# Will this change to a Trainium2 kernel pass its check?

The kernel runs 3 model parts in a row (gemma1b, dsv2, olmo1) on the 8 cores of one Trainium2 chip. It is written with Tile and Bass and kept as a source tree under src/, which a build step joins into one file. The check builds it, runs it in the instruction-level simulator with the race detector on, and compares the outputs with a reference. The source before the change passes.

## The change

~~~diff
--- a/src/common/stream.py
+++ b/src/common/stream.py
@@ -22,8 +22,8 @@
     def run(self, batches):
         for loads in batches:
             self.batch(*loads)
-def columns(tensor, source, count, dst=None):
+def pieces(tensor, source, cuts, dst=None):
     dst = tensor[:] if dst is None else dst
-    step = source.shape[2] // count
-    return [(tensor, source[:, :, at : at + step], dst[:, :, at : at + step]) for at in range(0, source.shape[2], step)]
+    edges = [0, *cuts, source.shape[1]]
+    return [(tensor, source[:, a:z, :], dst[:, a:z, :]) for a, z in zip(edges, edges[1:])]
 
--- a/src/dsv2/ffn.py
+++ b/src/dsv2/ffn.py
@@ -25,9 +25,9 @@
 def first(env, m):
     nc, b = env.nc, env.banks
     with env.lanes.section("dsv2.ffn", [m.hall2, m.gate, m.up, m.down, m.act, m.hida, m.hidb, m.parta, *b[:7]]) as s:
-        nc.gpsimd.memset(m.hida[:, 5, :], 0.0)
-        clear = s.pool.up(nc.gpsimd.memset(m.hidb[:, 5, :], 0.0))
-        nc.vector.wait_ge(s.pool.sem, clear)
+        nc.vector.memset(m.hida[:, 5, :], 0.0)
+        clear = s.dve.up(nc.vector.memset(m.hidb[:, 5, :], 0.0))
+        nc.vector.wait_ge(s.dve.sem, clear)
         ready = _lift(nc, s, m, b[0:3], TILES_ROWS, m.hida, 0, FIRST, env.stream.tick)
         nc.scalar.preload_act_table_set(LOG_EXP)
         _lower(nc, s, m, b[3:7], range(TILES), m.hida, m.parta, ready, 8 * FIRST)
--- a/src/dsv2/layer.py
+++ b/src/dsv2/layer.py
@@ -1,8 +1,8 @@
-from src.common.stream import columns
+from src.common.stream import pieces
 def rows(env, name):
     return env.ins["dsv2_" + name].rearrange("(k p) n -> p k n", p=128)
 def attention_loads(env, m):
-    return [[(w, rows(env, name))] for w, name in ((m.wkv, "w_kv"), (m.wq, "w_q"), (m.lift, "w_lift"), (m.wo, "w_o"))]
+    return {name: [(w, rows(env, name))] for w, name in ((m.wkv, "w_kv"), (m.wq, "w_q"), (m.lift, "w_lift"), (m.wo, "w_o"))}
 def pack(env, m):
     nc = env.nc
     with env.lanes.section("dsv2.pack", [m.wq, m.wkv, m.wqr, m.wkr]) as s:
@@ -12,10 +12,8 @@
         s.pool.up(nc.gpsimd.tensor_copy(m.wqr[:].rearrange("p k (h e) -> p k h e", h=2), q))
 def lift_loads(env, m):
     body = lambda t: t[:, : 16 * 684].rearrange("p (k n) -> p k n", k=16)
-    return [[(m.gate, rows(env, "w_gate"), body(m.gate))], columns(m.up, rows(env, "w_up"), 2, body(m.up))]
+    return [*pieces(m.gate, rows(env, "w_gate"), (4, 8, 12), body(m.gate)), (m.up, rows(env, "w_up"), body(m.up))]
 def lower_loads(env, m):
     down = env.ins["dsv2_w_down"]
-    body = down[:640, :].rearrange("(k p) n -> p k n", p=128)
-    parts = [*columns(m.down, body, 4, m.down[:, :5, :]), (m.down, down[640:, :], m.down[:44, 5, :])]
-    return [parts[:2], parts[2:]]
+    return [(m.down, down[:640, :].rearrange("(k p) n -> p k n", p=128), m.down[:, :5, :]), (m.down, down[640:, :], m.down[:44, 5, :])]
 
--- a/src/dsv2/plan.py
+++ b/src/dsv2/plan.py
@@ -37,7 +37,7 @@
     "hall2": (A + 3328, [128, 8, 16, 32], BF16),
     "act": (A + 34560, [128, 3, 208], F32),
     "hida": (A + 19744, [128, 6, 48], BF16),
-    "hidb": (A + 20736, [128, 6, 208], BF16),
+    "hidb": (A, [128, 6, 208], BF16),
     "parta": (A + 23232, [128, 8, 16, 6], BF16),
     "sumsa": (A + 24768, [128, 8, 16, 6], BF16),
     "partb": (A + 37920, [128, 8, 16, 26], BF16),
--- a/src/gemma1b/layer.py
+++ b/src/gemma1b/layer.py
@@ -1,12 +1,10 @@
-from src.common.stream import columns
 from src.gemma1b.config import HIDDEN_TILES
 def rows(env, name):
     return env.ins["gemma1b_" + name].rearrange("(k p) n -> p k n", p=128)
 def attention_loads(env, m):
     return [[(w, rows(env, name))] for w, name in ((m.wk, "w_k"), (m.wv, "w_v"), (m.wq, "w_q"), (m.wo, "w_o"))]
 def lift_loads(env, m):
-    up = columns(m.up, rows(env, "w_up"), 2)
-    return [[(m.gate, rows(env, "w_gate"))], [up[0]], [up[1]]]
+    return [[(m.gate, rows(env, "w_gate"))], [(m.up, rows(env, "w_up"))]]
 def lower_loads(env, m):
     down = env.ins["gemma1b_w_down"]
     full = len(HIDDEN_TILES) - 1
--- a/src/gemma1b/queries.py
+++ b/src/gemma1b/queries.py
@@ -9,6 +9,8 @@
         for part in range(2):
             for k in range(TILES):
                 last = nc.tensor.matmul(b[5 + part][:, :Q], m.wq[:, k, 128 * part : 128 * part + 128], m.hq[:, :, k, :], start=k == 0, stop=k == TILES - 1)
+                if part + k == 0:
+                    env.stream.tick()
             ready.append(s.pe.up(last))
         lo, hi = b[5][:, :Q], b[6][:, :Q]
         view = lambda ap: ap.rearrange("p (c t) -> p c t", c=8)
--- a/src/olmo1/layer.py
+++ b/src/olmo1/layer.py
@@ -1,11 +1,11 @@
 def loads(env, m):
     rows = lambda name: env.ins["olmo1_" + name].rearrange("(k p) n -> p k n", p=128)
     cache = lambda name: env.ins["olmo1_" + name].rearrange("b h s e -> s (b h) e")
-    wo = rows("w_o")
-    return [[load] for load in (
-        (m.k, cache("k_past")),
-        (m.wq, rows("w_q")), (m.wk, rows("w_k")), (m.wv, rows("w_v")),
-        (m.v, cache("v_past")),
-        (m.wo0, wo[:, 0:8, :]), (m.wo1, wo[:, 8:16, :]),
-    )]
+    k, wo = cache("k_past"), rows("w_o")
+    return {
+        "k0": [(m.k, k[:, :48, :], m.k[:, :48, :])], "k1": [(m.k, k[:, 48:, :], m.k[:, 48:, :])],
+        "qkv": [(m.wq, rows("w_q")), (m.wk, rows("w_k")), (m.wv, rows("w_v"))],
+        "v": [(m.v, cache("v_past"))],
+        "wo": [(m.wo0, wo[:, 0:8, :]), (m.wo1, wo[:, 8:16, :])],
+    }
 
--- a/src/schedule.py
+++ b/src/schedule.py
@@ -41,24 +41,26 @@
     o = env.arena.lay("olmo", o_plan.TABLE)
     t = setup.place(nc, env.arena)
     with tc.manual_schedule():
-        gemma_attention(env, g, t)
-        more = gemma_ffn(env, g, d)
-        dsv2_attention(env, d, g, more)
-        store0 = dsv2_out(env, d, g, o, outs)
+        gemma_attention(env, g, d, t)
+        gemma_ffn(env, g, d)
+        dsv2_attention(env, d, g)
+        dsv2_out(env, d, g, o)
         d_ffn.first(env, d)
         env.stream.gate()
-        env.stream.run(o_layer.loads(env, o)[2:])
-        y1, store1 = tail(env, d, o, outs)
+        more = o_layer.loads(env, o)
+        env.stream.batch(*more["k1"])
+        env.stream.batch(*more["qkv"])
+        store0, y1, store1 = tail(env, g, d, o, outs, more)
         o_output.clear(env, o)
         on_rank0(tc, lambda: (store0(), o_output.residual(env, o, y1), store1()))
         o_output.finish(env, o, outs[2])
-def gemma_attention(env, g, t):
-    nc, tc = env.nc, env.tc
+def gemma_attention(env, g, d, t):
+    nc, tc, stream = env.nc, env.tc, env.stream
     setup.load_first(nc, env.ins, env.c, t)
     pid = nc.sync.partition_id()
     g_entry.load(nc, env.ins, g, pid)
     setup.load_own(nc, env.ins, env.c, t, pid)
-    env.stream.run(g_layer.attention_loads(env, g))
+    stream.run(g_layer.attention_loads(env, g))
     nc.scalar.preload_act_table_set(LOG_EXP)
     with Round(tc, [g.hq[:], g.kvall[:], g.ysums[:], g.hall[:]]) as r:
         setup.fill_first(nc, env.lanes, env.arena, env.c, t)
@@ -69,27 +71,31 @@
         setup.load_rest(nc, env.ins, env.c, t)
         setup.mask(nc, env.lanes, env.c, t)
         g_queries.run(env, g)
-        env.stream.gate()
-        env.stream.run(g_layer.lift_loads(env, g))
+        stream.gate()
+        stream.run(g_layer.lift_loads(env, g))
         g_scores.run(env, g)
         g_mix.run(env, g)
         r.scatter(2, g.yhead[:])
         g_attn_out.run(env, g)
-        env.stream.gate()
-        env.stream.run(g_layer.lower_loads(env, g))
+        stream.gate()
+        more = d_layer.attention_loads(env, d)
+        stream.batch(*more["w_o"], *more["w_lift"])
         r.gather(3, g.h2[:])
         setup.fill_rest(nc, env.lanes, env.arena, env.c, t)
 def gemma_ffn(env, g, d):
+    stream = env.stream
     g_ffn.lift(env, g)
-    env.stream.gate()
-    env.stream.run(d_layer.attention_loads(env, d))
+    stream.gate()
+    stream.run(g_layer.lower_loads(env, g))
+    more = d_layer.attention_loads(env, d)
+    stream.batch(*more["w_kv"])
+    stream.batch(*more["w_q"])
     d_ffn.prepare(env, d)
-    first, *more = d_layer.lift_loads(env, d)
-    env.stream.batch(*first)
+    stream.batch(d_layer.lift_loads(env, d)[0])
     g_ffn.lower(env, g)
-    return more
-def dsv2_attention(env, d, g, more):
-    nc, tc = env.nc, env.tc
+def dsv2_attention(env, d, g):
+    nc, tc, stream = env.nc, env.tc, env.stream
+    more = d_layer.lift_loads(env, d)
     with Round(tc, [g.sumsa[:], d.hall[:], d.latall[:]]) as r:
         r.scatter(0, g.parta[:])
         d_layer.pack(env, d)
@@ -97,8 +103,8 @@
         g_ffn.lift_piece(env, g, 0, 4)
         nc.scalar.preload_act_table_set(LOG_EXP)
         g_fold.run(env, g, second=False)
-        env.stream.gate()
-        env.stream.run(more)
+        stream.gate()
+        stream.batch(*more[1:3])
         d_entry.run(env, d)
         r.gather(1, d.h[:])
         d_latent.run(env, d)
@@ -107,26 +113,25 @@
         g_ffn.lift_piece(env, g, 4, 7)
         nc.scalar.preload_act_table_set(LOG_EXP)
         d_queries.run(env, d)
-        env.stream.gate()
+        stream.gate()
+        stream.batch(*more[3:])
         d_ffn.prepare_lower(env, d)
-        env.stream.run(d_layer.lower_loads(env, d))
+        stream.batch(*d_layer.lower_loads(env, d))
         d_keys.run(env, d)
     d_scores.run(env, d)
     d_mix.run(env, d)
-def dsv2_out(env, d, g, o, outs):
+def dsv2_out(env, d, g, o):
     with Round(env.tc, [d.sums[:], d.hall2[:], g.sumsb[:]]) as r:
         r.scatter(0, d.part[:])
-        env.stream.run(o_layer.loads(env, o)[:1])
         g_ffn.lower_piece(env, g, 0, 9)
         r.scatter(2, g.partb[:])
         d_attn_out.run(env, d)
         env.stream.gate()
-        env.stream.run(o_layer.loads(env, o)[1:2])
+        env.stream.batch(*o_layer.loads(env, o)["k0"])
         r.gather(1, d.h[:])
         o_cache.run(env, o, 0, 48)
         g_fold.run(env, g, second=True)
-    return g_output.run(env, g, outs[0])
-def tail(env, d, o, outs):
+def tail(env, g, d, o, outs, more):
     nc, tc = env.nc, env.tc
     with Round(tc, [d.sumsa[:], o.hall[:], o.mixall[:], d.sumsb[:]]) as r:
         r.scatter(0, d.parta[:])
@@ -134,6 +139,9 @@
         d_ffn.lift_piece(env, d, 0, 2)
         nc.scalar.preload_act_table_set(LOG_EXP)
         d_fold.run(env, d, second=False)
+        env.stream.gate()
+        env.stream.batch(*more["v"])
+        env.stream.batch(*more["wo"])
         o_entry.run(env, o, d.y1t)
         r.gather(1, o.h[:])
         nc.scalar.preload_act_table_set(SILU)
@@ -148,5 +156,6 @@
         r.gather(2, o.mix[:])
         d_fold.run(env, d, second=True)
         o_output.project(env, o)
-    return d_output.run(env, d, outs[1])
+    store0 = g_output.run(env, g, outs[0])
+    return store0, *d_output.run(env, d, outs[1])
 
~~~

## Review

The diff replaces columns by pieces in src/common/stream.py and moves and regroups many loads, and it adds one gate call in tail and one tick call in src/gemma1b/queries.py. What do batch, gate, tick and run do with semaphores, queues and engines?

~~~text
$ cat -n src/common/stream.py | sed -n '1,40p'
1	class Stream:
2	    DEPTH = 8
3	    def __init__(self, tc):
4	        self.tc, self.turn = tc, 0
5	        self.sems = [tc.alloc_semaphore(f"stream{i}") for i in range(self.DEPTH)]
6	        self.pace, self.ticks, self.need = tc.alloc_semaphore("pace"), 0, 0
7	    def tick(self):
8	        self.tc.nc.tensor.nop().then_inc(self.pace, 1)
9	        self.ticks += 1
10	    def gate(self):
11	        self.need = self.ticks
12	    def batch(self, *loads):
13	        sem = self.sems[self.turn % self.DEPTH]
14	        tensors = list({id(load[0]): load[0] for load in loads}.values())
15	        with self.tc.tile_critical(name=f"load{self.turn}", done={(sem, 16 * len(loads)): [t[:] for t in tensors]}):
16	            if self.need:
17	                self.tc.nc.sync.wait_ge(self.pace, self.need)
18	                self.need = 0
19	            for tensor, source, *dst in loads:
20	                self.tc.nc.sync.dma_start(dst[0] if dst else tensor[:], source).then_inc(sem, 16)
21	        self.turn += 1
22	    def run(self, batches):
23	        for loads in batches:
24	            self.batch(*loads)
25	def columns(tensor, source, count, dst=None):
26	    dst = tensor[:] if dst is None else dst
27	    step = source.shape[2] // count
28	    return [(tensor, source[:, :, at : at + step], dst[:, :, at : at + step]) for at in range(0, source.shape[2], step)]
~~~

Lines 13-21 show that a batch is one tile_critical on nc.sync with 16 increments per load on one of eight semaphores, and that after a gate the next batch puts a wait for pace on nc.sync ahead of its loads, if any tick was traced before the gate. Hazards so far: a blocked sync queue, a reused stream semaphore, early overwrites. Following the src/schedule.py hunks: what is the old program order around the moved batches and store0?

~~~text
$ cat -n src/schedule.py | sed -n '30,109p'
30	import src.olmo1.scores as o_scores
31	import src.olmo1.token as o_token
32	from src.common import setup
33	from src.common.consts import GELU, LOG_EXP, SILU
34	from src.common.env import Env
35	from src.common.exchange import Round, on_rank0
36	def run(tc, ins, outs, stack):
37	    nc = tc.nc
38	    env = Env(tc, ins, stack)
39	    g = env.arena.lay("gemma", g_plan.TABLE)
40	    d = env.arena.lay("dsv2", d_plan.TABLE)
41	    o = env.arena.lay("olmo", o_plan.TABLE)
42	    t = setup.place(nc, env.arena)
43	    with tc.manual_schedule():
44	        gemma_attention(env, g, t)
45	        more = gemma_ffn(env, g, d)
46	        dsv2_attention(env, d, g, more)
47	        store0 = dsv2_out(env, d, g, o, outs)
48	        d_ffn.first(env, d)
49	        env.stream.gate()
50	        env.stream.run(o_layer.loads(env, o)[2:])
51	        y1, store1 = tail(env, d, o, outs)
52	        o_output.clear(env, o)
53	        on_rank0(tc, lambda: (store0(), o_output.residual(env, o, y1), store1()))
54	        o_output.finish(env, o, outs[2])
55	def gemma_attention(env, g, t):
56	    nc, tc = env.nc, env.tc
57	    setup.load_first(nc, env.ins, env.c, t)
58	    pid = nc.sync.partition_id()
59	    g_entry.load(nc, env.ins, g, pid)
60	    setup.load_own(nc, env.ins, env.c, t, pid)
61	    env.stream.run(g_layer.attention_loads(env, g))
62	    nc.scalar.preload_act_table_set(LOG_EXP)
63	    with Round(tc, [g.hq[:], g.kvall[:], g.ysums[:], g.hall[:]]) as r:
64	        setup.fill_first(nc, env.lanes, env.arena, env.c, t)
65	        g_entry.run(env, g)
66	        r.scatter(0, g.hmine[:])
67	        g_keys.run(env, g)
68	        r.gather(1, g.kvo[:])
69	        setup.load_rest(nc, env.ins, env.c, t)
70	        setup.mask(nc, env.lanes, env.c, t)
71	        g_queries.run(env, g)
72	        env.stream.gate()
73	        env.stream.run(g_layer.lift_loads(env, g))
74	        g_scores.run(env, g)
75	        g_mix.run(env, g)
76	        r.scatter(2, g.yhead[:])
77	        g_attn_out.run(env, g)
78	        env.stream.gate()
79	        env.stream.run(g_layer.lower_loads(env, g))
80	        r.gather(3, g.h2[:])
81	        setup.fill_rest(nc, env.lanes, env.arena, env.c, t)
82	def gemma_ffn(env, g, d):
83	    g_ffn.lift(env, g)
84	    env.stream.gate()
85	    env.stream.run(d_layer.attention_loads(env, d))
86	    d_ffn.prepare(env, d)
87	    first, *more = d_layer.lift_loads(env, d)
88	    env.stream.batch(*first)
89	    g_ffn.lower(env, g)
90	    return more
91	def dsv2_attention(env, d, g, more):
92	    nc, tc = env.nc, env.tc
93	    with Round(tc, [g.sumsa[:], d.hall[:], d.latall[:]]) as r:
94	        r.scatter(0, g.parta[:])
95	        d_layer.pack(env, d)
96	        nc.scalar.preload_act_table_set(GELU)
97	        g_ffn.lift_piece(env, g, 0, 4)
98	        nc.scalar.preload_act_table_set(LOG_EXP)
99	        g_fold.run(env, g, second=False)
100	        env.stream.gate()
101	        env.stream.run(more)
102	        d_entry.run(env, d)
103	        r.gather(1, d.h[:])
104	        d_latent.run(env, d)
105	        r.gather(2, d.lat[:])
106	        nc.scalar.preload_act_table_set(GELU)
107	        g_ffn.lift_piece(env, g, 4, 7)
108	        nc.scalar.preload_act_table_set(LOG_EXP)
109	        d_queries.run(env, d)
~~~

Those lines show the old order: store0 comes from dsv2_out, before d_ffn.first at line 48, and the diff moves g_output.run to the end of tail, after d_output's predecessors and the Olmo loads. What does g_output.run read and write, so that its later place in the order can be judged?

~~~text
$ cat -n src/gemma1b/output.py | sed -n '1,40p'
1	from src.common import leave
2	from src.common.arena import BF16
3	from src.common.exchange import to_rank0
4	from src.gemma1b.config import OWN, TILES, WIDTH
5	def run(env, m, out):
6	    tc, nc, lanes, c, b = env.tc, env.nc, env.lanes, env.c, env.banks
7	    with lanes.section("gemma.rows", [c.y0t, c.ident, m.nat, b[4], b[5]]) as s:
8	        leave.rows(nc, s, b[4:6], c.ident, lambda k: c.y0t[:, k, :], OWN, TILES, m.nat)
9	    every = nc.dram_tensor("y0_all", [8, OWN, WIDTH], BF16)
10	    to_rank0(tc, every, m.nat[:OWN, :])
11	    return lambda: nc.sync.dma_start(out.rearrange("(j c) d -> c j d", c=8), every[:, :, :])
~~~

Following the move of g_output.run in the src/schedule.py hunk and the hidb offset in the src/dsv2/plan.py hunk, the layout of every tensor decides which bytes are shared. Which offsets and shapes does the Dsv2 plan table give to its tiles?

~~~text
$ grep -rnE '^ *"[a-z0-9]+": \(|^[A-Z_, ]+ = |def lay' src/dsv2/plan.py
2:TABLE = {
3:    "wkv": (W + 69312, [128, 16, 576], BF16),
4:    "wq": (W + 87744, [128, 16, 384], BF16),
5:    "wqr": (W + 100032, [128, 16, 128], BF16),
6:    "lift": (W + 104128, [128, 4, 512], BF16),
7:    "wo": (W + 108224, [128, 2, 2048], BF16),
8:    "gate": (W + 116416, [128, 11040], BF16),
9:    "up": (W, [128, 11040], BF16),
10:    "down": (W + 22080, [128, 6, 2048], BF16),
11:    "wkr": (A + 25152, [128, 16, 128], BF16),
12:    "hall": (W + 138496, [128, 8, 16, 32], BF16),
13:    "xg": (A + 13280, [128, 16, 32], F32),
14:    "sq": (A + 15328, [128, 16, 32], BF16),
15:    "lv": (A + 13280, [128, 4, 256], BF16),
16:    "h": (A + 16352, [128, 16, 32], BF16),
17:    "rs": (A + 17376, [128, 32], F32),
18:    "lat": (A + 17504, [128, 5, 32], BF16),
19:    "latg": (A + 17824, [128, 4, 32], F32),
20:    "lsq": (A + 18336, [128, 4, 32], BF16),
21:    "lrs": (A + 18592, [128, 32], F32),
22:    "mix": (A + 18720, [128, 2, 256], BF16),
23:    "latall": (A + 29920, [128, 8, 5, 32], BF16),
24:    "q": (A + 32480, [128, 3, 256], BF16),
25:    "kn": (A + 34016, [128, 2, 256], BF16),
26:    "kr": (A + 35040, [128, 2, 256], BF16),
27:    "v": (A + 36064, [128, 2, 256], BF16),
28:    "t": (A + 47008, [128, 2, 256], F32),
29:    "sm": (W + 146688, [128, 4, 256], F32),
30:    "st": (A + 53888, [128, 16], F32),
31:    "p": (W + 138496, [128, 4, 256], F32),
32:    "pn": (W + 142592, [128, 4, 256], BF16),
33:    "pt": (W + 144640, [128, 2, 2, 256], BF16),
34:    "part": (A + 37088, [128, 8, 16, 32], BF16),
35:    "sums": (A + 22848, [128, 8, 16, 32], BF16),
36:    "x1": (A + 32480, [128, 16, 32], F32),
37:    "hall2": (A + 3328, [128, 8, 16, 32], BF16),
38:    "act": (A + 34560, [128, 3, 208], F32),
39:    "hida": (A + 19744, [128, 6, 48], BF16),
40:    "hidb": (A + 20736, [128, 6, 208], BF16),
41:    "parta": (A + 23232, [128, 8, 16, 6], BF16),
(45 lines in all)
~~~

g_output.run fills m.nat from c.y0t through banks b[4] and b[5] and calls to_rank0, and hidb moves from A + 20736 to A in the Dsv2 table. to_rank0 comes from src.common.exchange in the import at line 3. What does it wait on, and can the two calls now following each other in tail meet each other's increments?

~~~text
$ cat -n src/common/exchange.py | sed -n '1,60p'
1	from concourse import mybir
2	from concourse.libnrt import get_dma_mask_from_physical, logical_to_physical_core_id, PhysicalAddress
3	CHIP = [list(range(8))]
4	class Round:
5	    def __init__(self, tc, into):
6	        self.tc, self.into = tc, into
7	    def __enter__(self):
8	        self.ctx = self.tc.collective(replica_groups=CHIP, shared_outs=self.into, sems=len(self.into))
9	        self.cc = self.ctx.__enter__()
10	        return self
11	    def __exit__(self, *exc):
12	        return self.ctx.__exit__(*exc)
13	    def _send(self, i, mine, **how):
14	        count = self.cc.remote_dma_broadcast_einops(self.into[i], mine, remote_sem=self.cc.sems[i], **how)
15	        self.cc.wait_inc(self.cc.sems[i], count, acquire=[self.into[i]])
16	    def gather(self, i, mine, pattern="R p n t -> S p R n t"):
17	        self._send(i, mine, repeat=pattern)
18	    def scatter(self, i, mine, pattern="R p S n t -> S p R n t"):
19	        self._send(i, mine, rearrange=pattern)
20	def _route(arm, rank):
21	    phys = logical_to_physical_core_id(arm.logical - arm.logical % 8 + rank, arm.node_id_4)
22	    to = PhysicalAddress.from_phys(phys, node_id=arm.node_id_4)
23	    return to.pnc, to.rid, get_dma_mask_from_physical(int(arm) % 128, phys)
24	def to_rank0(tc, every, mine):
25	    nc = tc.nc
26	    nc.sync.dma_start(every[0], mine)
27	    with tc.collective(replica_groups=CHIP, shared_outs=[every[:]], sems=1, stream="rows") as cc:
28	        (arrived,) = cc.sems
29	        for arm in tc.SwitchCoreId(engines=[mybir.EngineType.Pool], n=128):
30	            rank = arm.logical % 8
31	            if rank:
32	                pid, rid, mask = _route(arm, 0)
33	                cc.remote_dma(every[rank], mine, remote_sem=arrived, pid=pid, routing_id=rid, dma_engine_mask=mask)
34	            else:
35	                cc.wait_entry_barrier(synchronizes=[every[:]])
36	                phys = [logical_to_physical_core_id(arm.logical + r, arm.node_id_4) for r in range(8)]
37	                total = sum(get_dma_mask_from_physical(p, phys[0]).bit_count() for p in phys[1:])
38	                cc.wait_inc(arrived, total, acquire=[every[:]])
39	def on_rank0(tc, body):
40	    for arm in tc.SwitchCoreId(engines=[mybir.EngineType.SP], n=128):
41	        if arm.logical % 8 == 0:
42	            body()
~~~

Lines 24-38 show that both output collectives use stream "rows" with one semaphore each, and that rank 0 alone waits for arrivals. Hazards named: a shared arrival count, and a tile nat rewritten while a send reads it. Which lib lines define the collective, its stream argument, its semaphores and its entry barrier?

~~~text
$ grep -rnE 'def collective|class .*Collective|entry_barrier|exit_barrier|stream: |stream=' lib/concourse
(library or docs, not printed)
~~~

That list gave kernel helpers and integration lines and did not show the Tile collective itself, so the arrival count remains open. Following m.nat and c.y0t in src/gemma1b/output.py: where are nat, y0t, hidb and their Dsv2 and Olmo counterparts placed, and who reads or writes them?

~~~text
$ grep -rnE '\bnat\b|y0t|y1t|hidb|to_rank0|^[AW] = |import.*\bA\b|\((A|A \+ ([0-9]{1,3}|[12][0-9]{3}|3[0-2][0-9]{2})), |to_rank0' src
src/olmo1/plan.py:1:from src.common.arena import BF16, F32, WEIGHT as W, WORK as A
src/gemma1b/output.py:3:from src.common.exchange import to_rank0
src/gemma1b/output.py:7:    with lanes.section("gemma.rows", [c.y0t, c.ident, m.nat, b[4], b[5]]) as s:
src/gemma1b/output.py:8:        leave.rows(nc, s, b[4:6], c.ident, lambda k: c.y0t[:, k, :], OWN, TILES, m.nat)
src/gemma1b/output.py:10:    to_rank0(tc, every, m.nat[:OWN, :])
src/gemma1b/plan.py:1:from src.common.arena import BF16, F32, WEIGHT as W, WORK as A
src/gemma1b/plan.py:10:    "xo": (A, [128, 1152], BF16),
src/gemma1b/plan.py:11:    "xt": (A + 2304, [128, 9, 48], F32),
src/gemma1b/plan.py:40:    "act": (A, [128, 3, 256], F32),
src/gemma1b/plan.py:41:    "hida": (A + 3072, [128, 7, 256], BF16),
src/gemma1b/plan.py:42:    "hidb": (A + 52096, [128, 7, 128], BF16),
src/gemma1b/plan.py:44:    "partb": (A, [128, 8, 9, 16], BF16),
src/gemma1b/plan.py:49:    "nat": (A + 47008, [128, 1152], BF16),
src/gemma1b/fold.py:9:    uses = [sums, m.fold, m.fsq, m.rs, m.x1, c.y0t, c.ident, c.ones, c.gain, c.eps, b[7], b[6]]
src/gemma1b/fold.py:26:        dve.up(nc.vector.tensor_tensor(c.y0t[:, :, a:z], yg, m.x1[:, :, a:z], ALU.add))
src/gemma1b/ffn.py:33:    with lanes.section("gemma.lift", [m.hall, m.gate, m.up, m.act, m.hidb, *b[: min(3, last - first)]]) as s:
src/gemma1b/ffn.py:34:        _lift(nc, s, m, b[0:3], TILES_ROWS[first:last], m.hidb, FIRST, OWN)
src/gemma1b/ffn.py:37:    with lanes.section("gemma.lower", [m.hidb, m.down, m.partb, *b[3 : 3 + min(3, last - first)]]) as s:
src/gemma1b/ffn.py:38:        _lower(nc, s, m, b[3:6], range(first, last), m.hidb, m.partb, (), 8 * (OWN - FIRST))
src/schedule.py:137:        o_entry.run(env, o, d.y1t)
src/common/consts.py:32:    "y0t": (CONST + 6528, [128, 9, 48], BF16),
src/common/exchange.py:24:def to_rank0(tc, every, mine):
src/dsv2/output.py:3:from src.common.exchange import to_rank0
src/dsv2/output.py:7:    with lanes.section("dsv2.rows", [m.y1t, c.ident, m.nat, b[4], b[5]]) as s:
src/dsv2/output.py:8:        leave.rows(nc, s, b[4:6], c.ident, lambda k: m.y1t[:, k, :], OWN, TILES, m.nat)
src/dsv2/output.py:10:    to_rank0(tc, every, m.nat[:OWN, :])
src/dsv2/plan.py:1:from src.common.arena import BF16, F32, WEIGHT as W, WORK as A
src/dsv2/plan.py:40:    "hidb": (A + 20736, [128, 6, 208], BF16),
src/dsv2/plan.py:45:    "y1t": (A + 51232, [128, 16, 32], BF16),
src/dsv2/plan.py:46:    "nat": (A + 26304, [128, 2048], BF16),
src/dsv2/fold.py:9:    with lanes.section("dsv2.fold", [sums, m.x1, m.y1t, c.ident, b[7]]) as s:
src/dsv2/fold.py:13:        s.dve.up(nc.vector.tensor_tensor(m.y1t[:, :, a:z], y, m.x1[:, :, a:z], ALU.add))
src/dsv2/ffn.py:27:    with env.lanes.section("dsv2.ffn", [m.hall2, m.gate, m.up, m.down, m.act, m.hida, m.hidb, m.parta, *b[:7]]) as s:
src/dsv2/ffn.py:29:        clear = s.pool.up(nc.gpsimd.memset(m.hidb[:, 5, :], 0.0))
src/dsv2/ffn.py:36:    with env.lanes.section("dsv2.lift", [m.hall2, m.gate, m.up, m.act, m.hidb, *b[5 : 5 + min(3, last - first)]]) as s:
src/dsv2/ffn.py:37:        _lift(nc, s, m, b[5:8], TILES_ROWS[first:last], m.hidb, FIRST, OWN)
src/dsv2/ffn.py:40:    with env.lanes.section("dsv2.lower", [m.hidb, m.down, m.partb, *b[5 : 5 + min(3, last - first)]]) as s:
src/dsv2/ffn.py:41:        _lower(nc, s, m, b[5:8], range(first, last), m.hidb, m.partb, (), 8 * (OWN - FIRST))
src/dsv2/attn_out.py:6:    uses = [m.sums, m.x1, m.sq, m.xg, m.rs, m.h, c.y0t, c.ident, c.ones, c.gain, c.eps, b[6], b[7]]
src/dsv2/attn_out.py:11:        x = c.y0t[:, :, :OWN]
(42 lines in all)
~~~

Gemma nat lies at A + 47008, Dsv2 nat at A + 26304, y1t at A + 51232, y0t in the constants, and Gemma partb at A, where hidb now goes. The back-to-back to_rank0 hazard is still open. Where do the docs describe the collective context, its streams, semaphore reuse and the barrier at entry?

~~~text
$ grep -rnE 'stream=|entry barrier|wait_entry_barrier|back-to-back|back to back|remote_sem|wait_inc|shared_outs' docs
(library or docs, not printed)
~~~

docs/trainium-docs/programming-models/02-tile.md line 329 asks that a wait_inc come behind the sends of its own core that it counts, and ahead of any next collective with equal replica_groups and stream or with the same semaphore; ranks 1-7 trace no wait_inc here, so the hazard stays open. Following tc.collective in to_rank0: which lines of the Tile source choose its semaphores and decide what the next collective on the same stream waits for?

~~~text
$ grep -rnE 'def collective|def wait_entry_barrier|def wait_inc|same .stream|stream[`:]|parity|alternat|entry barrier' lib/concourse/tile.py
(library or docs, not printed)
~~~

That list pointed to lib/concourse/tile.py lines 619-624, which tie shared barrier semaphores and a token to the replica groups, the stream and alternate_barrier_sems, with exceptions where an entry is given. It did not yet decide the arrival count. How are the arrival semaphores sems and the entry signals of two consecutive collectives on one named stream ordered, on ranks that have no wait?

~~~text
$ cat -n lib/concourse/tile.py | sed -n '602,681p'
(library or docs, not printed)
~~~

Lines 616-627 let rank 0 issue a second ready signal only after its first arrivals landed; whether ranks 1-7, which receive nothing, can signal early is still open. Following nat at A + 47008, now written at the end of tail: which Olmo tiles reach A + 47008 to A + 49312, how many batches does Gemma's lower_loads make, and where is setup's staging placed?

~~~text
$ grep -rnE '"[a-z0-9]+": \((A \+ (2[5-9]|3[0-9]|4[0-9])[0-9]{3}),|down\[|full|def (place|load_rest|fill_rest)|return \[|stage' src
src/olmo1/mix.py:9:        full = pe.up(last)
src/olmo1/mix.py:12:        nc.vector.wait_ge(pe.sem, full)
src/olmo1/output.py:10:        full = s.pe.up(last)
src/olmo1/output.py:11:        nc.vector.wait_ge(s.pe.sem, full)
src/olmo1/layer.py:5:    return [[load] for load in (
src/olmo1/plan.py:32:    "x": (A + 30400, [128, 2048], BF16),
src/olmo1/cache.py:15:            full = pe.up(end)
src/olmo1/cache.py:18:                nc.vector.wait_ge(pe.sem, full)
src/olmo1/cache.py:21:                nc.scalar.wait_ge(pe.sem, full)
src/olmo1/scores.py:12:        full = pe.up(last)
src/olmo1/scores.py:13:        nc.vector.wait_ge(pe.sem, full)
src/olmo1/token.py:15:                full = pe.up(last)
src/olmo1/token.py:17:                nc.scalar.wait_ge(pe.sem, full)
src/olmo1/token.py:21:        nc.scalar.wait_ge(pe.sem, full)
src/gemma1b/mix.py:10:            full = s.pe.up(last)
src/gemma1b/mix.py:11:            nc.vector.wait_ge(s.pe.sem, full)
src/gemma1b/layer.py:6:    return [[(w, rows(env, name))] for w, name in ((m.wk, "w_k"), (m.wv, "w_v"), (m.wq, "w_q"), (m.wo, "w_o"))]
src/gemma1b/layer.py:9:    return [[(m.gate, rows(env, "w_gate"))], [up[0]], [up[1]]]
src/gemma1b/layer.py:12:    full = len(HIDDEN_TILES) - 1
src/gemma1b/layer.py:14:    body = down[: 128 * full, :].rearrange("(k p) n -> p k n", p=128)
src/gemma1b/layer.py:15:    return [[(m.down, body, m.down[:, :full, :]), (m.down, down[128 * full :, :], m.down[:tail, full, :])]]
src/gemma1b/plan.py:14:    "rs": (A + 49600, [128, 48], F32),
src/gemma1b/plan.py:21:    "hq": (A + 39712, [128, 8, 9, 24], BF16),
src/gemma1b/plan.py:22:    "vt": (A + 47008, [128, 2, 384], BF16),
src/gemma1b/plan.py:23:    "v": (A + 43168, [128, 3, 256], BF16),
src/gemma1b/plan.py:30:    "pn": (A + 26688, [128, 2, 384], BF16),
src/gemma1b/plan.py:31:    "pt": (A + 28224, [128, 3, 192], BF16),
src/gemma1b/plan.py:32:    "st": (A + 29376, [128, 16], F32),
src/gemma1b/plan.py:33:    "mix": (A + 29440, [128, 2, 192], BF16),
src/gemma1b/plan.py:35:    "ysums": (A + 49792, [128, 8, 9, 24], BF16),
src/gemma1b/plan.py:36:    "t": (A + 30208, [128, 9, 48], F32),
src/gemma1b/plan.py:37:    "h2": (A + 31936, [128, 9, 48], BF16),
src/gemma1b/plan.py:38:    "x1": (A + 45280, [128, 9, 48], F32),
src/gemma1b/plan.py:39:    "hall": (A + 32800, [128, 8, 9, 48], BF16),
src/gemma1b/plan.py:46:    "sumsb": (A + 49792, [128, 8, 9, 16], BF16),
src/gemma1b/plan.py:49:    "nat": (A + 47008, [128, 1152], BF16),
src/gemma1b/fold.py:12:        full = ffn.fold(nc, pe, c.ident, b[7], lambda r: sums[:, r, :, :], TILES * t, None if second else env.stream.tick)
src/gemma1b/fold.py:15:        nc.scalar.wait_ge(pe.sem, full)
src/gemma1b/ffn.py:18:        lambda n, k: m.down[: ROWS[k], k, 128 * n : 128 * n + 128],
src/gemma1b/attn_out.py:15:        full = pe.up(last)
(93 lines in all)
~~~

Gemma's lower_loads is one batch (layer.py line 15), so k0 becomes turn 14 on turn 6's semaphore; the one Olmo tile matched from A + 25000 is x at A + 30400. Staging was not shown and stays open. Following line 35 of exchange.py and lib/concourse/tile.py line 1200: can early signals from ranks 1-7 meet a first barrier wait?

~~~text
$ cat -n lib/concourse/tile.py | sed -n '1200,1260p'
(library or docs, not printed)
~~~

Lines 1200-1209 say that a core whose first operation in the basic block is a transfer has the barrier wait on that transfer, and line 35 of exchange.py makes rank 0 wait explicitly; they show no guard against a peer signalling again early, so that hazard weighs most. Does the run on 8 cores report a second signal that can meet the first barrier wait?

## Verdict

1. The change moves g_output.run from dsv2_out to the end of tail, directly before d_output.run. Both call to_rank0 on the same groups and stream "rows", and neither sets alternate_barrier_sems or an entry, so they share barrier semaphores (tile.py 618-621).
2. Before, the tail Round lay between them. Its scatters and gathers (exchange.py 13-19) made each core receive from its peers, which likely ordered the first barrier before the second signal.
3. Now no Round lies between. In to_rank0 (exchange.py 29-38) only rank 0's arm traces wait_inc. The ready signal waits for the arrivals announced so far, bar settled ones, on the slots it takes and on those of the previous collective with its token, and on trn2 on some of earlier ones that wait_inc has named since (tile.py 611-615), which likely binds rank 0 alone. A rank of 1-7 that passed the first barrier and sent its rows can signal again while a peer still waits at the first barrier. That increment can stand in for a slower rank's first one: likely a semaphore race.
4. hidb at A spans 6*208*2 = 2496 bytes and overlaps Gemma partb, sent by r.scatter(2) in dsv2_out before d_ffn.first. No local_sem is passed, so Tile tracks that send; the section's wait was not read.
5. Gemma nat spans A + 47008 to A + 49312; the Olmo x ends at A + 34496. Olmo tiles in other ranges were not read.
6. Turn 14 (k0) reuses turn 6's semaphore (DEPTH 8) after d_attn_out.
7. Early wo and lift loads against setup's staging stay open.

Forecast: semaphore race.

## The check

~~~text
tile_stack_gemma1b_dsv2_olmo1.py: 49 modules, 1502 lines
E   concourse.bass_interp.WorkerRaceCondition: Worker process crashed during simulation: 1 (exit code 1), 2 (exit code 1), 3 (exit code 1), 4 (exit code 1), 5 (exit code 1), 6 (exit code 1), 7 (exit code 1), 8 (exit code 1)
E   Worker 1 raised bass_rust.SemaphoreRace: Pool (I-3238) waits for semaphore $254 monotonic_254 >= 16, which can be met by core 0 (I-3231) (incremented it to 2), core 6 (I-3231) (incremented it to 4), core 4 (I-3231) (incremented it to 6), core 1 (I-3231) (incremented it to 8), core 2 (I-3231) (incremented it to 10), core 5 (I-3231) (incremented it to 12), core 3 (I-3231) (incremented it to 14), core 7 (I-3231) (incremented it to 16) and also by core 7 (I-3231) (incremented it to 16), core 7 (I-3404) (incremented it to 18), core 4 (I-3404) (incremented it to 20), core 6 (I-3404) (incremented it to 22), core 1 (I-3404) (incremented it to 24), core 2 (I-3404) (incremented it to 26), core 5 (I-3404) (incremented it to 28), core 3 (I-3404) (incremented it to 30): on hardware the wait may pass after either.
E   (The other workers' errors are in this exception's `raised`, and on stderr.)
1 failed
~~~

## Finding the cause

The run answered yes: one increment by I-3231 and seven by I-3404 can also meet the wait I-3238 for 16, each adding 2. The output does not name the source lines. Following the instruction names and semaphore $254: which traces in check.log tie I-3231, I-3238 and I-3404 to the two to_rank0 collectives?

~~~text
$ grep -rnE 'I-3231\b|I-3238\b|I-3404\b|exchange\.py|output\.py|schedule\.py|SemaphoreRace: ' check.log
31:bass_rust.SemaphoreRace: core 4 (I-3404) increments semaphore 254:monotonic_254 from 18 to 20 and is ordered neither after Pool (I-3235)'s wait for it >= 16 nor after core 6 (I-3231) (incremented it to 2), core 4 (I-3231) (incremented it to 4), core 1 (I-3231) (incremented it to 6), core 2 (I-3231) (incremented it t
47:bass_rust.SemaphoreRace: core 7 (I-3404) increments semaphore 254:monotonic_254 from 18 to 20 and is ordered neither after Pool (I-3240)'s wait for it >= 16 nor after core 1 (I-3231) (incremented it to 2), core 6 (I-3231) (incremented it to 4), core 4 (I-3231) (incremented it to 6), core 2 (I-3231) (incremented it t
63:bass_rust.SemaphoreRace: core 7 (I-3404) increments semaphore 254:monotonic_254 from 18 to 20 and is ordered neither after Pool (I-3236)'s wait for it >= 16 nor after core 4 (I-3231) (incremented it to 2), core 6 (I-3231) (incremented it to 4), core 1 (I-3231) (incremented it to 6), core 2 (I-3231) (incremented it t
79:bass_rust.SemaphoreRace: core 7 (I-3404) increments semaphore 254:monotonic_254 from 18 to 20 and is ordered neither after Pool (I-3234)'s wait for it >= 16 nor after core 6 (I-3231) (incremented it to 2), core 4 (I-3231) (incremented it to 4), core 1 (I-3231) (incremented it to 6), core 2 (I-3231) (incremented it t
95:bass_rust.SemaphoreRace: core 7 (I-3404) increments semaphore 254:monotonic_254 from 18 to 20 and is ordered neither after Pool (I-3242)'s wait for it >= 16 nor after core 3 (I-3231) (incremented it to 2), core 6 (I-3231) (incremented it to 4), core 4 (I-3231) (incremented it to 6), core 1 (I-3231) (incremented it t
109:bass_rust.SemaphoreRace: Pool (I-3238) waits for semaphore $254 monotonic_254 >= 16, which can be met by core 0 (I-3231) (incremented it to 2), core 6 (I-3231) (incremented it to 4), core 4 (I-3231) (incremented it to 6), core 1 (I-3231) (incremented it to 8), core 2 (I-3231) (incremented it to 10), core 5 (I-3231)
125:bass_rust.SemaphoreRace: core 7 (I-3404) increments semaphore 254:monotonic_254 from 18 to 20 and is ordered neither after Pool (I-3237)'s wait for it >= 16 nor after core 5 (I-3231) (incremented it to 2), core 6 (I-3231) (incremented it to 4), core 4 (I-3231) (incremented it to 6), core 1 (I-3231) (incremented it 
141:bass_rust.SemaphoreRace: core 7 (I-3404) increments semaphore 254:monotonic_254 from 18 to 20 and is ordered neither after Pool (I-3241)'s wait for it >= 16 nor after core 2 (I-3231) (incremented it to 2), core 6 (I-3231) (incremented it to 4), core 4 (I-3231) (incremented it to 6), core 1 (I-3231) (incremented it 
156:E   Worker 1 raised bass_rust.SemaphoreRace: Pool (I-3238) waits for semaphore $254 monotonic_254 >= 16, which can be met by core 0 (I-3231) (incremented it to 2), core 6 (I-3231) (incremented it to 4), core 4 (I-3231) (incremented it to 6), core 1 (I-3231) (incremented it to 8), core 2 (I-3231) (incremented it to
~~~

The matched log lines name no source lines, but the counts start at 2 and the wait is for 16, so I-3231 is the first use of semaphore 254, likely the first "rows" collective. The earlier grep pointed to lib/concourse/tile.py line 2058 for the stream argument. What does a separate stream key or alternate_barrier_sems promise and cost?

~~~text
$ cat -n lib/concourse/tile.py | sed -n '2053,2132p'
(library or docs, not printed)
~~~

Those lines show that barrier semaphores are held per key, which includes the stream, and that a new key likely costs one more never-cleared semaphore; alternate_barrier_sems was not explained there. Does giving each output its own stream remove the reported second increments on semaphore 254, and does the build find the extra semaphore?

The message names Pool's wait I-3238 for semaphore 254 >= 16, met by the eight increments of 2 from I-3231, or by the last of them with seven later ones from I-3404. The changed tail calls g_output.run and d_output.run in succession, and both reach to_rank0, whose line 27 in exchange.py opens a collective on stream "rows", so both share one barrier semaphore. In to_rank0 only rank 0's arm waits for arrivals. Another rank that has passed the first barrier and issued its send can signal the second collective while a peer still waits at the first, so its second increment can replace a slower rank's first. Before, the tail Round separated the collectives, which likely ordered them. Moving g_output.run to the end of tail set it off.

~~~diff
--- a/src/common/exchange.py
+++ b/src/common/exchange.py
@@ -21,10 +21,10 @@
     phys = logical_to_physical_core_id(arm.logical - arm.logical % 8 + rank, arm.node_id_4)
     to = PhysicalAddress.from_phys(phys, node_id=arm.node_id_4)
     return to.pnc, to.rid, get_dma_mask_from_physical(int(arm) % 128, phys)
-def to_rank0(tc, every, mine):
+def to_rank0(tc, every, mine, stream):
     nc = tc.nc
     nc.sync.dma_start(every[0], mine)
-    with tc.collective(replica_groups=CHIP, shared_outs=[every[:]], sems=1, stream="rows") as cc:
+    with tc.collective(replica_groups=CHIP, shared_outs=[every[:]], sems=1, stream=stream) as cc:
         (arrived,) = cc.sems
         for arm in tc.SwitchCoreId(engines=[mybir.EngineType.Pool], n=128):
             rank = arm.logical % 8
--- a/src/dsv2/output.py
+++ b/src/dsv2/output.py
@@ -7,6 +7,6 @@
     with lanes.section("dsv2.rows", [m.y1t, c.ident, m.nat, b[4], b[5]]) as s:
         leave.rows(nc, s, b[4:6], c.ident, lambda k: m.y1t[:, k, :], OWN, TILES, m.nat)
     every = nc.dram_tensor("y1_all", [8, OWN, WIDTH], BF16)
-    to_rank0(tc, every, m.nat[:OWN, :])
+    to_rank0(tc, every, m.nat[:OWN, :], "dsv2.rows")
     return every, lambda: nc.sync.dma_start(out.rearrange("(j c) d -> c j d", c=8), every[:, :, :])
 
--- a/src/gemma1b/output.py
+++ b/src/gemma1b/output.py
@@ -7,6 +7,6 @@
     with lanes.section("gemma.rows", [c.y0t, c.ident, m.nat, b[4], b[5]]) as s:
         leave.rows(nc, s, b[4:6], c.ident, lambda k: c.y0t[:, k, :], OWN, TILES, m.nat)
     every = nc.dram_tensor("y0_all", [8, OWN, WIDTH], BF16)
-    to_rank0(tc, every, m.nat[:OWN, :])
+    to_rank0(tc, every, m.nat[:OWN, :], "gemma.rows")
     return lambda: nc.sync.dma_start(out.rearrange("(j c) d -> c j d", c=8), every[:, :, :])
 
~~~

The build likely gives each output collective its own barrier semaphore, so each wait for 16 meets one set of eight increments. The semaphore race on 254 should vanish and the check likely passes. The remaining risk is a hazard that the early stop hid, such as staging or the extra semaphore.

~~~text
tile_stack_gemma1b_dsv2_olmo1.py: 49 modules, 1502 lines
Relative error of output 0 in the simulator: 5.047e-03
Relative error of output 1 in the simulator: 6.667e-03
Relative error of output 2 in the simulator: 7.552e-03
1 passed
~~~

The fix was run again with one part left out at a time (lines of the changed kernel):
- src/common/exchange.py:24: needed; without it: E   TypeError: common_exchange__to_rank0() takes 3 positional arguments but 4 were given
- src/common/exchange.py:27: needed; without it: E   concourse.bass_interp.WorkerRaceCondition: Worker process crashed during simulation: 1 (exit code 1), 2 (exit code 1), 3 (exit code 1), 4 (exit code 1), 5 (exit code 1), 6 (exit code 1), 7 (exit c
- src/dsv2/output.py:10: needed; without it: E   TypeError: common_exchange__to_rank0() missing 1 required positional argument: 'stream'
- src/gemma1b/output.py:10: needed; without it: E   TypeError: common_exchange__to_rank0() missing 1 required positional argument: 'stream'

## Why

The change moves g_output.run from dsv2_out to the end of tail in src/schedule.py, directly before d_output.run. Each calls to_rank0, whose line 27 in src/common/exchange.py opened both collectives on stream "rows", and only rank 0's arm there traces wait_inc. The run raised SemaphoreRace: worker 1's Pool wait I-3238 for semaphore 254 >= 16 could be met by eight increments of I-3231, or by one of them and seven of I-3404, likely the second collective's. Separate streams, "gemma.rows" and "dsv2.rows", passed; with the line 27 edit left out, the check again ended in WorkerRaceCondition. The runs do not isolate the tail Round, formerly between them, as what ordered them.

In these runs two to_rank0 collectives on one stream failed with no Round between them, and held with a Round between them or on separate streams.

Read before the verdict: src/common/stream.py:1-40, src/schedule.py:30-109, src/gemma1b/output.py:1-40, src/common/exchange.py:1-60, lib/concourse/tile.py:602-681, lib/concourse/tile.py:1200-1260.
